# Will this change to a Trainium2 kernel pass its check?

The kernel runs 3 model parts in a row (switch, bloom560, glmedge) on the 8 cores of one Trainium2 chip. It is written with Tile and Bass and kept as a source tree under src/, which a build step joins into one file. The check builds it, runs it in the instruction-level simulator with the race detector on, and compares the outputs with a reference. The source before the change passes.

## The change

~~~diff
--- a/src/glmedge/sections.py
+++ b/src/glmedge/sections.py
@@ -1,12 +1,12 @@
 from src.bloom560 import mlp as bloom_mlp
 from src.bloom560.config import FT
 from src.common.order import finished, section
-from src.common.warm import touch
+from src.common.warm import touch, warm
 from src.glmedge import mlp
 def feed(k):
     with section(
         k, "glm_mlp",
-        pe="ps w3g w3u x4n x4 hid3 wd3 ident",
+        pe="ps w3g w3u x4n x4 hid3 wd3 ident zeros",
         act="ps gate3 x4 zeros",
         dve="ps gate3 hid3",
     ):
@@ -19,14 +19,16 @@
         bloom_mlp.round_own(k, 1, bloom_mlp.add_partial(k, 1))
         finished(k, k.pe, "hid2", "pr_1", "wd2_2", "wd2_3")
         mlp.down(k, mlp.gate_up(k, turned))
+        warm(k, 6, 2)
 def finish(k):
-    with section(k, "glm_sum", pe="ps same16 parts3_0 parts3_1 parts3_2 parts3_3 parts3_4 pick3 y1b_0 y1b_1", act="ps zeros", dve="ps"):
+    with section(k, "glm_sum", pe="ps same16 parts3_0 parts3_1 parts3_2 parts3_3 parts3_4 pick3 y1b_0 y1b_1 zeros", act="ps zeros", dve="ps"):
         touch(k, spare=6)
         for n in range(2):
             mlp.residual(k, n)
             mlp.add_up(k, n)
         for n in range(2, 5):
             mlp.residual(k, n)
+        warm(k, 5, 2)
         for n in range(2, 5):
             mlp.add_up(k, n)
 
~~~

## Review

The diff adds calls warm(k, 6, 2) and warm(k, 5, 2) and a new import from src.common.warm, and adds the tile zeros to two PE section lists. Where is warm defined, and which other callers use it?

~~~text
$ grep -rnE 'warm\(|import .*warm|common.warm|zeros' src
src/bloom560/sections.py:7:from src.common.warm import touch, warm
src/bloom560/sections.py:15:        pe="ps comb back_in ident z2 zeros vrows vquads wraw2 ba2 wext2 bx2",
src/bloom560/sections.py:16:        act="ps zeros y0b mv2 z2t",
src/bloom560/sections.py:20:        k.act.wait(k.nc.scalar, k.act(k.nc.scalar.activation(k.a.y0b[:, 767:768], k.a.zeros[:, 0:1], ACTF.Copy)))
src/bloom560/sections.py:24:        warm(k, 4, 2)
src/bloom560/sections.py:26:        warm(k, 4, 7)
src/bloom560/sections.py:33:        pe="ps ident wqkv2 zall2_0 zall2_1 zall2_2 zall2_3 vt2 qa2 qb2 k2 p2 pt2 v2 nat2 zeros",
src/bloom560/sections.py:34:        act="ps zeros bias2 qa2 vt2 v2 s2 negm2 p2 pt2 mix2",
src/bloom560/sections.py:41:        warm(k, 3, 6)
src/bloom560/sections.py:53:        pe="ps zeros ones brow2 ident y0b got2 wo2 z3 hid2 wu2_0 wu2_1 wu2_2 wu2_3 wd2_0 wd2_1",
src/bloom560/sections.py:54:        act="ps zeros mv2 shift2 z3 colv hid2 cols",
src/bloom560/sections.py:61:        warm(k, 2, 4)
src/bloom560/sections.py:102:        act="zeros colv w3u r3 gate3 y1r",
src/bloom560/front.py:4:from src.common.warm import warm
src/bloom560/front.py:30:    warm(k, 4, 12)
src/bloom560/outproj.py:5:from src.common.warm import warm
src/bloom560/outproj.py:23:    warm(k, 3, 8)
src/switch/experts.py:44:def down(k, hid, zeros, got):
src/switch/experts.py:46:    k.pool.wait(nc.tensor, zeros)
src/switch/sections.py:8:from src.common.warm import touch, warm
src/switch/sections.py:14:        pe="ps ident zeros six x1all h1t w_raw qa1 qb1 k1 p1 pt1 v1 nat1 flip",
src/switch/sections.py:23:        warm(k, 3, 12)
src/switch/sections.py:44:        warm(k, 3, 5)
src/switch/sections.py:91:        pe="ps ident selg compact xo got1a got1b wo1 sel h1 zeros below mown owner mine ones split blocks nrowb six eight sloperow",
src/switch/sections.py:92:        act="ps zeros junk_s rr h1",
src/switch/sections.py:109:        warm(k, 6, 2)
src/switch/sections.py:113:        warm(k, 6, 6)
src/switch/sections.py:118:        pe="ps sent_in compact hc w_e_gate w_e_up hid1 w_e_down expand eo zeros",
src/switch/sections.py:119:        act="ps zeros colv hc relu1 eo back wraw2 wqkv2",
src/switch/sections.py:124:        warm(k, 6, 5)
src/switch/sections.py:136:        warm(k, 4, 14)
src/switch/outproj.py:3:from src.common.warm import warm
src/switch/outproj.py:35:    warm(k, 6, 4)
src/common/warm.py:2:def warm(k, bank, n):
src/common/warm.py:5:        k.nc.tensor.matmul(out, k.a.zeros[:, 0:128], k.a.zeros[:], start=True, stop=True)
src/common/warm.py:9:        nc.tensor.matmul(k.a.bank(bank)[0:1, 0:1], column(name), k.a.zeros[:, 0:1], start=True, stop=True)
src/common/warm.py:14:            last = eng.activation(cell, k.a.zeros[rows, 0:1], ACTF.Copy) if eng is nc.scalar else eng.memset(cell, 0.0)
src/common/constants.py:14:    ("zeros", [512], BF),
src/common/constants.py:18:ALL = "side ident flip below blocks ones zeros count pos16 counti row16 same16 owner"
src/common/constants.py:24:    g.memset(a.zeros[:], 0.0)
(49 lines in all)
~~~

The grep places warm at src/common/warm.py:2 with a matmul from k.a.zeros at line 5, and its printed callers in bloom560 and switch pass banks 2, 3, 4 and 6. What do warm and touch do with a bank, and which semaphores do they count?

~~~text
$ cat -n src/common/warm.py | sed -n '1,40p'
1	from src.common.kernel import ACTF
2	def warm(k, bank, n):
3	    out = k.a.bank(bank) if isinstance(bank, int) else bank
4	    for _ in range(n):
5	        k.nc.tensor.matmul(out, k.a.zeros[:, 0:128], k.a.zeros[:], start=True, stop=True)
6	def touch(k, pe="", act="", dve="", bank=7, spare=6):
7	    nc, column = k.nc, k.a.first_column
8	    for name in pe.split():
9	        nc.tensor.matmul(k.a.bank(bank)[0:1, 0:1], column(name), k.a.zeros[:, 0:1], start=True, stop=True)
10	    for names, eng, c, row in ((act, nc.scalar, k.act, 0), (dve, nc.vector, k.dve, 32)):
11	        cells = [column(name) for name in names.split()] + ([] if spare is None else [k.a.bank(spare)[row : row + 1, 0:1]])
12	        for cell in cells:
13	            rows = slice(0, 128) if cell.shape[0] == 128 else slice(row, row + 1)
14	            last = eng.activation(cell, k.a.zeros[rows, 0:1], ACTF.Copy) if eng is nc.scalar else eng.memset(cell, 0.0)
15	        c.wait(eng, c(last))
16	    return k.dve.n
~~~

The earlier grep showed touch imported next to warm, and the diff uses section and finished from src.common.order. How does a section order accesses to PSUM and the listed tiles?

~~~text
$ cat -n src/common/order.py | sed -n '1,60p'
1	from contextlib import contextmanager
2	class Counter:
3	    def __init__(self, tc, name, engine):
4	        self.sem, self.engine, self.n = tc.alloc_semaphore(name), engine, 0
5	        self.seen = {}
6	    def __call__(self, ins, by=1):
7	        ins.then_inc(self.sem, by)
8	        self.n += by
9	        return self.n
10	    def wait(self, engine, tick):
11	        if tick > self.seen.get(engine, 0):
12	            engine.wait_ge(self.sem, tick)
13	            self.seen[engine] = tick
14	    def reset(self):
15	        self.n, self.seen = 0, {}
16	def finished(k, counter, *names, before=0):
17	    k.early.setdefault((counter.sem, counter.n - before), []).extend(getattr(k.a, x)[:] for x in names)
18	@contextmanager
19	def section(k, name, **uses):
20	    counters = dict(pe=k.pe, act=k.act, dve=k.dve, pool=k.pool)
21	    for c in counters.values():
22	        c.reset()
23	    k.stream.reset()
24	    k.early, done = {}, {}
25	    with k.tc.tile_critical(name=name, done=done):
26	        yield
27	        for which, names in uses.items():
28	            c = counters[which]
29	            assert c.n, (name, which)
30	            done.setdefault((c.sem, c.n), []).extend(getattr(k.a, x)[:] for x in names.split())
31	        for key, tensors in (*k.early.items(), *k.stream.done.items()):
32	            done.setdefault(key, []).extend(tensors)
~~~

The diff places both warm calls in src/glmedge/sections.py. What stands around them, before and after each hunk?

~~~text
$ cat -n src/glmedge/sections.py | sed -n '1,60p'
1	from src.bloom560 import mlp as bloom_mlp
2	from src.bloom560.config import FT
3	from src.common.order import finished, section
4	from src.common.warm import touch
5	from src.glmedge import mlp
6	def feed(k):
7	    with section(
8	        k, "glm_mlp",
9	        pe="ps w3g w3u x4n x4 hid3 wd3 ident",
10	        act="ps gate3 x4 zeros",
11	        dve="ps gate3 hid3",
12	    ):
13	        touch(k, act="y2_1 y2_3", dve="y2_0 y2_2 y2_4", spare=None)
14	        finished(k, k.act, "y2_1", "y2_3")
15	        finished(k, k.dve, "y2_0", "y2_2", "y2_4")
16	        turned = mlp.turn(k)
17	        k.nc.scalar.preload_act_table_set("silu_and_others")
18	        bloom_mlp.down(k, 0, 1, range(10, FT))
19	        bloom_mlp.round_own(k, 1, bloom_mlp.add_partial(k, 1))
20	        finished(k, k.pe, "hid2", "pr_1", "wd2_2", "wd2_3")
21	        mlp.down(k, mlp.gate_up(k, turned))
22	def finish(k):
23	    with section(k, "glm_sum", pe="ps same16 parts3_0 parts3_1 parts3_2 parts3_3 parts3_4 pick3 y1b_0 y1b_1", act="ps zeros", dve="ps"):
24	        touch(k, spare=6)
25	        for n in range(2):
26	            mlp.residual(k, n)
27	            mlp.add_up(k, n)
28	        for n in range(2, 5):
29	            mlp.residual(k, n)
30	        for n in range(2, 5):
31	            mlp.add_up(k, n)
~~~

The diff calls mlp.gate_up, mlp.down, mlp.residual and mlp.add_up from src/glmedge. Which PSUM banks do these write and read, and what waits guard them?

~~~text
$ cat -n src/glmedge/mlp.py | sed -n '1,80p'
1	from src.common.arena import BF
2	from src.common.columns import eight
3	from src.common.kernel import ACTF, ALU
4	from src.common.order import finished
5	from src.glmedge.config import FT, KT, PIECES
6	BANKS = (2, 7, 3, 4, 5)
7	class Fold:
8	    def __init__(self, k, w):
9	        self.k, self.w, self.ticks = k, w, {}
10	    def multiply(self, tiles=range(KT), on_dve=False):
11	        k, s, v, w = self.k, self.k.nc.scalar, self.k.nc.vector, self.w
12	        for t in tiles:
13	            x, g = w[:, 0, t, :], eight(k.a, "glmedge_g_m", t)
14	            self.ticks[t] = (k.dve, k.dve(v.tensor_scalar_mul(x, x, g))) if on_dve else (k.act, k.act(s.activation(x, x, ACTF.Copy, scale=g)))
15	    def add(self, tiles=range(KT), done=0):
16	        k, v, w = self.k, self.k.nc.vector, self.w
17	        for t in tiles:
18	            if t >= done:
19	                counter, tick = self.ticks[t]
20	                counter.wait(v, tick)
21	            last = v.scalar_tensor_tensor(w[:, 0, t, :], w[:, 1, t, :], eight(k.a, "glmedge_g_m", t, 1), w[:, 0, t, :], op0=ALU.mult, op1=ALU.add)
22	        k.dve(last)
23	def turn(k):
24	    nc, a, act = k.nc, k.a, k.act
25	    ticks = []
26	    for half, bank in enumerate((5, 6)):
27	        out = a.bank(bank, dtype=BF)[:, 0:512]
28	        for t in range(4):
29	            last = nc.tensor.transpose(out[:, 128 * t : 128 * t + 128], a.x4n[:, 4 * half + t :: KT], a.ident[:])
30	        k.pe.wait(nc.scalar, k.pe(last))
31	        ticks.append(act(nc.scalar.copy(a.x4[:, 4 * half : 4 * half + 4, :], out.rearrange("p (k r) -> p k r", k=4))))
32	    return ticks
33	def gate_up(k, turned):
34	    nc, a, pe, v, s, dve, act = k.nc, k.a, k.pe, k.nc.vector, k.nc.scalar, k.dve, k.act
35	    hid = a.hid3[:].rearrange("p m t -> p (m t)")
36	    ticks = []
37	    for i, w in enumerate((a.w3g, a.w3u)):
38	        for first, n in ((0, 4), (4, 2)):
39	            for m in range(first, first + n):
40	                out = a.bank(3 + 2 * i + first // 4)[:, 128 * (m % 4) : 128 * (m % 4) + 128]
41	                for t in range(KT):
42	                    act.wait(nc.tensor, turned[i or t // 4])
43	                    last = nc.tensor.matmul(out, w[:, 0, t, m::FT], a.x4[:, t, :], start=t == 0, stop=t == KT - 1)
44	            tick = pe(last)
45	            pe.wait(v if i else s, tick)
46	            lo, hi = 128 * first, 128 * (first + n)
47	            if i == 0:
48	                gate = act(s.activation(a.gate3[:, lo:hi], a.bank(3 + first // 4)[:, 0 : hi - lo], ACTF.Silu))
49	            else:
50	                act.wait(v, gate)
51	                ticks.append(dve(v.tensor_tensor(hid[:, lo:hi], a.gate3[:, lo:hi], a.bank(5 + first // 4)[:, 0 : hi - lo], op=ALU.mult)))
52	    return ticks
53	def down(k, hid):
54	    nc, a, pe = k.nc, k.a, k.pe
55	    for n, cols in enumerate(PIECES):
56	        out = a.bank(BANKS[n])[:, 0 : cols.stop - cols.start]
57	        for m in range(FT):
58	            k.dve.wait(nc.tensor, hid[m // 4])
59	            last = nc.tensor.matmul(out, a.hid3[:, m, :], a.wd3[:, m, cols], start=m == 0, stop=m == FT - 1)
60	        eng, c, copy = (nc.scalar, k.act, nc.scalar.copy) if n % 2 else (nc.vector, k.dve, nc.vector.tensor_copy)
61	        pe.wait(eng, pe(last))
62	        c(copy(getattr(a, f"part3_{n}")[:], out), by=2)
63	        finished(k, c, f"part3_{n}", before=1)
64	def rows(n):
65	    return slice(32 * (n // 2), 32 * (n // 2) + 16)
66	def pieces(k):
67	    return [(getattr(k.a, f"y2_{n}")[rows(n), :], cols) for n, cols in enumerate(PIECES)]
68	def total(k, n):
69	    return k.a.bank(n % 2)[rows(n), 0 : PIECES[n].stop - PIECES[n].start]
70	def residual(k, n):
71	    cols, y1b = slice(PIECES[n].start % 1024, (PIECES[n].stop - 1) % 1024 + 1), (k.a.y1b_0, k.a.y1b_1)
72	    k.nc.tensor.matmul(total(k, n), k.a.pick3[0:32, :], y1b[cols.start // 512][0:32, cols.start % 512 : (cols.stop - 1) % 512 + 1], start=True, stop=False)
73	def add_up(k, n):
74	    nc, a = k.nc, k.a
75	    tick = k.pe(nc.tensor.matmul(total(k, n), a.same16[:], getattr(a, f"parts3_{n}")[:], start=False, stop=True))
76	    eng, c, copy = (nc.scalar, k.act, nc.scalar.copy) if n % 2 else (nc.vector, k.dve, nc.vector.tensor_copy)
77	    k.pe.wait(eng, tick)
78	    c(copy(getattr(a, f"y2_{n}")[rows(n), :], total(k, n)), by=2)
79	    finished(k, c, f"y2_{n}", before=1)
~~~

In feed the added warm writes bank 6 after the last counted matmul of down (mlp.py 59-61), while order.py 28-30 signs ps and zeros off at k.pe.n. Finish begins with touch(spare=6), whose scalar and vector cells lie in bank 6. Hazards: uncounted writes to bank 6 across sections; bank 6 against gate_up's reader at mlp.py 51; bank 5 in finish against earlier readers; zeros freed early. How does tile_critical treat done and the entry of the next section?

~~~text
$ grep -rnE 'tile_critical|critical' lib/concourse
(library or docs, not printed)
~~~

The files read so far do not show what runs between feed and finish of src/glmedge/sections.py, nor who else handles the psum tile ps. Where are they called, and where are ps and bank set?

~~~text
$ grep -rnE 'feed\(|finish\(|def bank|\bps\b.*=|sections|tile_critical|BANKS' src
src/bloom560/sections.py:114:def feed(k):
src/bloom560/mlp.py:6:BANKS = ((None, 2, 7, 3), (4, 5, 6, 3))
src/bloom560/mlp.py:10:    for g, number in enumerate(BANKS[side]):
src/bloom560/mlp.py:59:    k.dve(k.nc.vector.tensor_copy((k.a.y1b_0, k.a.y1b_1)[half][:], k.a.ps[:, lo:hi]), by=2)
src/bloom560/mlp.py:63:    return k.pe(k.nc.tensor.matmul(k.a.ps[:, lo:hi], k.a.ident[:], (k.a.pr_0, k.a.pr_1)[half][:], start=False, stop=True, skip_group_check=True))
src/bloom560/outproj.py:10:        nc.tensor.matmul(a.ps[:, lo:hi], a.ones[0:1, :], a.brow2[0:1, 0, lo:hi], start=True, stop=False, skip_group_check=True)
src/bloom560/outproj.py:12:        nc.tensor.matmul(a.ps[:, lo:hi], a.ident[:], a.y0b[:, at : at + hi - lo], start=False, stop=False, skip_group_check=True)
src/bloom560/outproj.py:18:            last = nc.tensor.matmul(a.ps[:, lo:hi], a.got2[:, r, :], a.wo2[:, r, lo:hi], start=False, stop=r == 7, skip_group_check=True)
src/bloom560/outproj.py:33:    first = dve(v.tensor_scalar(a.z3[:, 0:512], a.ps[:, 0:512], a.mv2[:, 0:1], a.mv2[:, 1:2], op0=ALU.subtract, op1=ALU.mult))
src/bloom560/outproj.py:35:    second = act(s.activation(a.z3[:, 512:1024], a.ps[:, 512:1024], ACTF.Identity, bias=a.shift2[:], scale=a.mv2[:, 1:2]))
src/switch/fallback.py:36:            nc.tensor.matmul(a.ps[:, lo:hi], a.ident[:], a.fterm[:, i, lo:hi], start=False, stop=i == 1, skip_group_check=True)
src/switch/route.py:17:    nc, a, ps = k.nc, k.a, k.a.bank(7)
src/switch/route.py:19:    nc.tensor.matmul(ps[:, 0:8], a.below[:], a.mown[:], start=True, stop=True)
src/switch/route.py:20:    nc.tensor.matmul(ps[:, 16:17], a.owner[:].rearrange("p d j -> p (d j)"), a.mine[:, 0:1], start=True, stop=True)
src/switch/route.py:21:    return k.pe(nc.tensor.matmul(ps[0:1, 64:128], a.ones[:, 0:1], a.split[:].rearrange("p r c -> p (r c)"), start=True, stop=True))
src/switch/route.py:23:    nc, a, v, dve, pe, ps = k.nc, k.a, k.nc.vector, k.dve, k.pe, k.a.bank(7)
src/switch/route.py:28:    ranks = dve(v.scalar_tensor_tensor(a.rank[:], ps[:, 0:8], 1.0, a.mown[:], op0=ALU.add, op1=ALU.mult))
src/switch/route.py:30:    before = pe(nc.tensor.matmul(ps[:, 17:18], a.blocks[:], a.nrowb[:, 0:1], start=True, stop=True))
src/switch/outproj.py:8:        k.nc.tensor.matmul(k.a.ps[:, lo:hi], k.a.ident[:], k.a.xo[:, lo:hi], start=True, stop=False)
src/switch/outproj.py:12:        k.nc.tensor.matmul(k.a.ps[:, lo:hi], k.a.got1a[:, r, :], k.a.wo1[:, r, lo:hi], start=False, stop=r == 7)
src/switch/outproj.py:19:            last = nc.tensor.matmul(a.ps[rows, lo:hi], a.got1b[64:128, r, :], a.wo1[64:128, r // 2, lo:hi], start=False, stop=r >= 6, skip_group_check=True)
src/switch/outproj.py:39:    act.wait(nc.tensor, act(s.activation(a.h1[:, 512:D], a.ps[:, 512:D], ACTF.Copy, scale=a.rr[:, 0:1])))
src/switch/combine.py:7:            last = nc.tensor.matmul(a.ps[:, lo:hi], a.comb[:, h, :], a.back_in[:, h, lo:hi], start=False, stop=h == 1, skip_group_check=True)
src/schedule.py:2:from src.bloom560 import sections as bloom
src/schedule.py:5:from src.glmedge import sections as glm
src/schedule.py:6:from src.switch import sections as switch
src/schedule.py:42:        bloom.feed(k)
src/schedule.py:48:            glm.feed(k)
src/schedule.py:53:            glm.finish(k)
src/common/arena.py:25:        self.ps = nc.alloc_psum_tensor("ps", [128, 4096], F32)
src/common/arena.py:31:    def bank(self, b, n=1, dtype=F32):
src/common/order.py:25:    with k.tc.tile_critical(name=name, done=done):
src/glmedge/sections.py:6:def feed(k):
src/glmedge/sections.py:22:def finish(k):
src/glmedge/sections.py:23:    with section(k, "glm_sum", pe="ps same16 parts3_0 parts3_1 parts3_2 parts3_3 parts3_4 pick3 y1b_0 y1b_1", act="ps zeros", dve="ps"):
src/glmedge/mlp.py:6:BANKS = (2, 7, 3, 4, 5)
src/glmedge/mlp.py:56:        out = a.bank(BANKS[n])[:, 0 : cols.stop - cols.start]
src/glmedge/front.py:20:        last = v.tensor_tensor(a.x3r[0:32, lo:hi], a.ps[0:32, lo:hi], a.brow2[0:32, 1, lo:hi], op=ALU.add)
~~~

The library grep pointed to the declaration of tile_critical at lib/concourse/tile_rust.pyi 849, and the source grep placed ps as one PSUM tensor at src/common/arena.py:25. How does a section with done start and finish, and does it cover instructions issued after the signed counter value?

~~~text
$ cat -n lib/concourse/tile_rust.pyi | sed -n '845,915p'
(library or docs, not printed)
~~~

The source grep shows glm.feed at src/schedule.py:48 and glm.finish at line 53. Which steps stand between them, so which engine work might order the uncounted warm matmuls before the touch cells in bank 6?

~~~text
$ cat -n src/schedule.py | sed -n '1,70p'
1	from concourse import mybir
2	from src.bloom560 import sections as bloom
3	from src.common.exchange import Blocks, Rows, exchange, on_rank0, relay
4	from src.glmedge import mlp as glm_mlp
5	from src.glmedge import sections as glm
6	from src.switch import sections as switch
7	from src.switch.fallback import fallback, read_flag
8	HEADS, ROWS = "R p S t -> S p R t", "R (S j) a f -> S (R j) a f"
9	def run(k):
10	    a = k.a
11	    y0, y1 = Rows(k, [a.y0b], k.outs[0]), Rows(k, [a.y1b_0, a.y1b_1], k.outs[1])
12	    y2 = Blocks(k, glm_mlp.pieces(k), a.y2all, k.outs[2])
13	    with k.tc.manual_schedule():
14	        switch.attend(k)
15	        exchange(k, [(a.got1a[0:64], a.mix1a[0:64]), (a.got1b[64:128], a.mix1b[64:128])], rearrange=HEADS)
16	        switch.dispatch(k)
17	        exchange(k, [(a.sent_in[:], a.sent[:])], rearrange=ROWS, sizes=dict(j=16))
18	        switch.expert(k)
19	        quarters = (a.zall2_0, a.zall2_1, a.zall2_2, a.zall2_3)
20	        with relay(k, [a.back_in[:], *(x[:] for x in quarters)], []) as to:
21	            to.send(a.back_in[:], a.back[:], rearrange=ROWS, sizes=dict(j=16))
22	            to.settle()
23	            fallback(k, read_flag(k))
24	            bloom.begin(k)
25	            for b, out in enumerate(quarters):
26	                to.send(out[:].rearrange("p r k t -> p r (k t)"), a.z2t[:, b, :, :].rearrange("p k t -> p (k t)"), repeat="R p f -> S p R f")
27	        bloom.attend(k)
28	        y0.own()
29	        exchange(k, [(a.got2[:], a.mix2[:])], rearrange=HEADS)
30	        bloom.project(k)
31	        outs = [a.h3p[:], a.prq3[0:32, :], a.pr_0[:], a.x4n[:], a.pr_1[:]]
32	        with relay(k, outs, [y0.moves()]) as to:
33	            to.swap([(a.h3p[:], a.h3t[:])])
34	            to.move(y0.moves())
35	            bloom.neighbour(k)
36	            to.swap([(a.prq3[0:32, :], a.pq3[32:64, :])])
37	            to.swap([(a.pr_0[:], a.pp_0[:])])
38	            bloom.rows(k)
39	            to.send(a.x4n[:], a.z4[1:32:2, :], repeat="R j f -> S (R j) f")
40	            to.settle()
41	            to.swap([(a.pr_1[:], a.pp_1[:])])
42	        bloom.feed(k)
43	        on_rank0(k, y0.store)
44	        parts = [(getattr(a, f"parts3_{n}")[:], getattr(a, f"part3_{n}")[:]) for n in range(len(glm_mlp.PIECES))]
45	        with relay(k, [out for out, _ in parts], [y1.moves(0), y1.moves(1), y2.moves()]) as to:
46	            to.move(y1.moves(0))
47	            on_rank0(k, lambda: y1.store(0))
48	            glm.feed(k)
49	            to.move(y1.moves(1))
50	            on_rank0(k, lambda: (y1.store(1), y1.own()))
51	            for part in parts:
52	                to.send(*part, rearrange="R (S j) f -> S (R j) f", sizes=dict(j=16))
53	            glm.finish(k)
54	            y2.own()
55	            to.move(y2.moves())
56	        on_rank0(k, y2.store, mybir.EngineType.Activation)
~~~

The stub lines declare the done argument but do not show what it covers. schedule.py 45-53 puts y1 moves, y1.own and the sends of part3 between feed and finish, none of them a tensor-engine wait in those lines. Which docs pages state what a section with done promises, and how its semaphores and tail instructions are treated?

~~~text
$ grep -rnE 'done=|done\b.*(section|semaphore|critical)|tile_critical' docs
(library or docs, not printed)
~~~

The docs grep pointed to docs/trainium-docs/programming-models/02-tile.md lines 118 to 160 for sections with done, shared ordering between Tile and the kernel, and the cases in which drains stay. What holds the next section back there: the signed counts alone, or also each engine's own drain, and does the count cover later tensor-engine instructions?

~~~text
$ cat -n docs/trainium-docs/programming-models/02-tile.md | sed -n '134,166p'
(library or docs, not printed)
~~~

The docs lines answered it: done removes the entry wait and the exit drain. The drains stay, with a warning, if the dict omits a tensor that is written in the context or has been placed by hand through alloc_sbuf_tensor_at, or if a sem_clear or dma_reset stands in the body. Tile makes code after the section, where it depends on what the body did with a listed tile, wait for the values under which the tile is listed. A value of k.pe.n does not cover matmuls issued after that tick. Between feed and finish the schedule calls on_rank0 and the move and send of the relay opened at line 45, all imported from src/common/exchange.py. Does any of them make the tensor engine signal after the added warm, which could still order the bank 6 writes before touch?

~~~text
$ cat -n src/common/exchange.py | sed -n '1,80p'
1	from contextlib import contextmanager
2	from concourse import mybir
3	from concourse.replica_groups import get_cc_xor_peer_info
4	from src.common.arena import BF
5	from src.common.kernel import CORES
6	def exchange(k, parts, **pattern):
7	    sent = k.nc.gpsimd.remote_dma_broadcast_local_sem_inc * len(parts)
8	    with k.tc.collective(replica_groups=CORES, shared_outs=[out for out, _ in parts], sems=len(parts) + 1) as cc:
9	        local, sems = cc.sems[0], cc.sems[1:]
10	        for (out, in_), sem in zip(parts, sems):
11	            inc = cc.remote_dma_broadcast_einops(out, in_, remote_sem=sem, local_sem=local, **pattern)
12	            cc.wait_inc(sem, inc, acquire=[out])
13	        cc.wait_inc(local, sent, acquire_for_writing=[in_ for _, in_ in parts], block_collective=True)
14	class Relay:
15	    def __init__(self, k, cc):
16	        self.k, self.cc, self.sems, self.leaving, self.moved = k, cc, list(cc.sems), [], []
17	        self.sent, self.gone = self.take(2)
18	    def take(self, n):
19	        taken, self.sems = self.sems[:n], self.sems[n:]
20	        return taken
21	    def swap(self, pairs):
22	        cc, sems = self.cc, self.take(len(pairs))
23	        for arm in self.k.tc.SwitchCoreId([mybir.EngineType.Pool], n=128):
24	            peer, back = (get_cc_xor_peer_info(x, 1, node_id_4=arm.node_id_4) for x in (arm.logical, arm.logical ^ 1))
25	            for (out, in_), sem in zip(pairs, sems):
26	                cc.remote_dma(out, in_, remote_sem=sem, pid=peer.peer_pid, routing_id=peer.peer_routing_id, dma_engine_mask=engines(peer, in_))
27	            for (out, in_), sem in zip(pairs, sems):
28	                cc.wait_inc(sem, engines(back, in_).bit_count(), acquire=[out])
29	    def send(self, out, in_, **pattern):
30	        (sem,) = self.take(1)
31	        self.cc.wait_inc(sem, self.cc.remote_dma_broadcast_einops(out, in_, remote_sem=sem, local_sem=self.sent, **pattern), acquire=[out])
32	        self.leaving.append(in_)
33	    def settle(self):
34	        if self.leaving:
35	            inc = self.k.nc.gpsimd.remote_dma_broadcast_local_sem_inc * len(self.leaving)
36	            self.cc.wait_inc(self.sent, inc, acquire_for_writing=self.leaving, block_collective=True)
37	        self.leaving = []
38	    def move(self, moves):
39	        n, cc = len(moves), self.cc
40	        sems = self.take(min(n, 2))
41	        for arm in self.k.tc.SwitchCoreId([mybir.EngineType.Pool], n=128):
42	            rank = arm.logical % 8
43	            info = lambda of, r: get_cc_xor_peer_info(of, r, node_id_4=arm.node_id_4)
44	            total = lambda i: sum(engines(info(arm.logical ^ r, r), moves[i][0], i, n).bit_count() for r in range(1, 8))
45	            for i, (part, _, place) in enumerate(moves if rank else ()):
46	                peer = info(arm.logical, rank)
47	                cc.remote_dma(place(rank), part, remote_sem=sems[-(i == n - 1)], local_sem=self.gone, pid=peer.peer_pid, routing_id=peer.peer_routing_id, dma_engine_mask=engines(peer, part, i, n))
48	            for sem, which in zip(sems, (range(n - 1), [n - 1])[-len(sems) :] if not rank else ()):
49	                cc.wait_inc(sem, sum(map(total, which)), acquire=[moves[i][1] for i in which])
50	        self.moved += [(part, i, n) for i, (part, _, _) in enumerate(moves)]
51	    def end(self):
52	        self.settle()
53	        for arm in self.k.tc.SwitchCoreId([mybir.EngineType.Pool], n=128) if self.moved else ():
54	            rank = arm.logical % 8
55	            if rank:
56	                peer = get_cc_xor_peer_info(arm.logical, rank, node_id_4=arm.node_id_4)
57	                left = sum(engines(peer, part, i, n).bit_count() for part, i, n in self.moved)
58	                self.cc.wait_inc(self.gone, left, acquire_for_writing=[part for part, _, _ in self.moved])
59	@contextmanager
60	def relay(k, outs, moves):
61	    sems = len(outs) + sum(min(len(call), 2) for call in moves) + 2
62	    outs = outs + [every for call in moves for _, every, _ in call]
63	    with k.tc.collective(replica_groups=CORES, shared_outs=outs, sems=sems, stream="swap") as cc:
64	        to = Relay(k, cc)
65	        yield to
66	        to.end()
67	def on_rank0(k, work, *engines):
68	    for arm in k.tc.SwitchCoreId([mybir.EngineType.SP, *engines], n=128):
69	        if arm.logical % 8 == 0:
70	            work()
71	def engines(peer, part, i=0, of=1):
72	    bits = [1 << b for b in range(16) if peer.peer_dma_mask >> b & 1]
73	    n = max(1, min(part.shape[0] // 4, len(bits)))
74	    if n < len(bits):
75	        n = min(n, len(bits) // min(of, 4))
76	    first = n * i % len(bits)
77	    return sum(bits[first : first + n])
78	class Rows:
79	    def __init__(self, k, tiles, out):
80	        rows, at, self.k, self.parts = out[:, :].rearrange("(b r j) f -> b r j f", b=4, r=8), 0, k, []
~~~

Exchange.py answered it: its waits go through collective semaphores, and its core switches name Pool and SP; no shown line makes the tensor engine signal after the added warm. Open: the uncounted bank 6 writes against the cells of touch in finish. Does the check report a race there?

## Verdict

1. The change adds two zero matmuls into bank 6 at the end of feed and two into bank 5 inside finish, and lists zeros under pe. 2. Bank 6 inside feed: the vector engine reads it at mlp.py 51, and down waits for those ticks at line 58 before the warm. Closed. 3. Bank 5 in finish: down writes it for n=4 and a counted vector copy reads it (mlp.py 60-62); ps is listed under dve. The open sums lie in banks 0 and 1 (line 69), and counted add_up matmuls follow the warm on the tensor engine. Likely safe. 4. Bank 6 at the end of feed: warm.py 5 attaches no increment. The last tensor-engine tick is in down (mlp.py 61), so order.py 30 lists ps and zeros at a value reached before the warm. Section done values replace the exit drain here, so later users of ps wait for that value and for the act and dve values that list ps, none of which follows the warm. 5. Finish begins with touch(spare=6): scalar writes row 0 and vector writes row 32 of bank 6 (warm.py 10-14), while the warm writes all its rows. Before, the last feed matmul was counted. Now nothing read orders these writes: schedule.py 49-52 and exchange.py show collective semaphores and Pool or SP switches, without a tensor-engine signal after the warm. Elapsed time through the sends is no order. This risk weighs most and comes out as a data race.

Forecast: data race.

## The check

~~~text
tile_stack_switch_bloom560_glmedge.py: 40 modules, 1963 lines
E   concourse.bass_interp.WorkerRaceCondition: Worker process crashed during simulation: 1 (exit code 1), 2 (exit code 1), 3 (exit code 1), 4 (exit code 1), 5 (exit code 1), 6 (exit code 1), 7 (exit code 1), 8 (exit code 1)
E   Worker 1 raised bass_rust.PsumBankConflict: PSUM bank conflict (core 0): DVE WRITE(ps) and the earlier PE WRITE(ps) both use PSUM bank 6, partitions 32-63, and nothing orders them: the earlier instruction is PE instruction #1585 and engine DVE is only synchronized with PE instructions through #1583. Two engines may not access one 2048-byte PSUM bank within the same 32-partition quadrant at the same time, reads included and whether or not their bytes overlap (here partitions 0-127 on PE and 32-32 on DVE): the bank is one single-ported RAM per partition and the hardware does not arbitrate. On trn2 the NEFF runs to completion and NRT reports TRAINIUM_NC_ERROR_TYPE_PSUM_COLLISION (NRT_EXEC_COMPLETED_WITH_ERR, code 1004), a colliding read can return corrupted data and a colliding Activation or DVE write is mostly dropped; measured for every pairing of a PE write, an Activation read or write and a DVE read or write in one block, clean across quadrants and across banks. Order the two with a semaphore wait, or put them on different banks. (neuron-cc's scheduler fences such pairs, in a pa
E   Prior Instruction I-4827 :  PE Matmult out=[dt.float32@ps_set+3072:[[4096, 128], [1, 512]]] in=[dt.bfloat16@timed_kernel/zeros_104_set:[[512, 128], [1, 512]], dt.bfloat16@timed_kernel/zeros_104_set:[[512, 128], [1, 128]]] start_tensor_calc=True stop_tensor_calc=True tile_size=(128, 128) tile_position=(0, 0)  layer=timed_kernel
E   Current Instruction I-5032 : DVE Memset wait:S[DMAHOSTGEN2_88]>=24 out=[dt.float32@ps_set+134144:[[4096, 1], [1, 1]]] mode=Const constant=0  update:S[dve]++1 layer=timed_kernel
E   Prior WRITE AP: PhysicalAccessPattern(ap=[[4096, 128], [1, 512]], offset=3072, dtype=dt.float32, dynamic_ap_info=None, memref='ps', memsetref='ps_set', shape_register=None, bass_ap=None)
E   Current WRITE AP: PhysicalAccessPattern(ap=[[4096, 1], [1, 1]], offset=134144, dtype=dt.float32, dynamic_ap_info=None, memref='ps', memsetref='ps_set', shape_register=None, bass_ap=None)
E   Prior Instruction Traceback:
E     File "test_sim_stack_switch_bloom560_glmedge.py", line 1161, in test_tile_stack_switch_bloom560_glmedge
E       _rtest()
E     File "test_sim_stack_switch_bloom560_glmedge.py", line 867, in test_tile_stack_switch_bloom560_glmedge
E       _ret = tile_stack_switch_bloom560_glmedge_kernel(tc, ins, outs)
E     File "src/main.py:32, in tile_stack_switch_bloom560_glmedge_kernel
E       schedule__run(k)
E     File "src/schedule.py:48, in schedule__run
E       glmedge_sections__feed(k)
E     File "src/glmedge/sections.py:22, in glmedge_sections__feed
E       common_warm__warm(k, 6, 2)
E     File "src/common/warm.py:5, in common_warm__warm
E       k.nc.tensor.matmul(out, k.a.zeros[:, 0:128], k.a.zeros[:], start=True, stop=True)
E   Current Instruction Traceback:
E     File "test_sim_stack_switch_bloom560_glmedge.py", line 1161, in test_tile_stack_switch_bloom560_glmedge
E       _rtest()
E     File "test_sim_stack_switch_bloom560_glmedge.py", line 867, in test_tile_stack_switch_bloom560_glmedge
E       _ret = tile_stack_switch_bloom560_glmedge_kernel(tc, ins, outs)
E     File "src/main.py:32, in tile_stack_switch_bloom560_glmedge_kernel
E       schedule__run(k)
E     File "src/schedule.py:53, in schedule__run
E       glmedge_sections__finish(k)
E     File "src/glmedge/sections.py:25, in glmedge_sections__finish
E       common_warm__touch(k, spare=6)
E     File "src/common/warm.py:14, in common_warm__touch
E       last = eng.activation(cell, k.a.zeros[rows, 0:1], common_kernel__ACTF.Copy) if eng is nc.scalar else eng.memset(cell, 0.0)
E   (The other workers' errors are in this exception's `raised`, and on stderr.)
1 failed
~~~

## Finding the cause

The check answered the open question: vector memset I-5032 at touch conflicts with matmul I-4827 of warm(k, 6, 2) in bank 6. Vector is synchronized with tensor instructions through #1583, and the conflicting one is #1585. Does counting the last warm matmul on k.pe, which moves the value that lists ps, remove this conflict?

The message names a PSUM bank conflict in bank 6 of ps: a tensor-engine matmul from warm.py 5, called at the end of feed, against the vector memset of touch at warm.py 14 in finish. Vector is synchronized through tensor instruction #1583; the conflicting matmul is #1585, two later, and warm(k, 6, 2) issues two matmuls. The last counted matmul of feed is that of down (mlp.py 59-61), since warm gives its matmuls no increment. Section in order.py 30 therefore lists ps at a k.pe value reached before the warm, and the memset of touch(k, spare=6) in finish is synchronized with the tensor engine no further than #1583, although it also waits for a DMA semaphore. The added line warm(k, 6, 2) set it off. Counting its last matmul makes the closing value cover both.

~~~diff
--- a/src/common/warm.py
+++ b/src/common/warm.py
@@ -2,7 +2,8 @@
 def warm(k, bank, n):
     out = k.a.bank(bank) if isinstance(bank, int) else bank
     for _ in range(n):
-        k.nc.tensor.matmul(out, k.a.zeros[:, 0:128], k.a.zeros[:], start=True, stop=True)
+        last = k.nc.tensor.matmul(out, k.a.zeros[:, 0:128], k.a.zeros[:], start=True, stop=True)
+    return last
 def touch(k, pe="", act="", dve="", bank=7, spare=6):
     nc, column = k.nc, k.a.first_column
     for name in pe.split():
--- a/src/glmedge/sections.py
+++ b/src/glmedge/sections.py
@@ -19,7 +19,7 @@
         bloom_mlp.round_own(k, 1, bloom_mlp.add_partial(k, 1))
         finished(k, k.pe, "hid2", "pr_1", "wd2_2", "wd2_3")
         mlp.down(k, mlp.gate_up(k, turned))
-        warm(k, 6, 2)
+        k.pe(warm(k, 6, 2))
 def finish(k):
     with section(k, "glm_sum", pe="ps same16 parts3_0 parts3_1 parts3_2 parts3_3 parts3_4 pick3 y1b_0 y1b_1 zeros", act="ps zeros", dve="ps"):
         touch(k, spare=6)
~~~

The kernel should build and the bank 6 conflict should be gone, because the value that lists ps now follows both warm matmuls. The warm in bank 5 of finish precedes counted add_up matmuls, so the check likely passes with outputs that match the reference.

~~~text
tile_stack_switch_bloom560_glmedge.py: 40 modules, 1964 lines
Relative error of output 0 in the simulator: 4.141e-03
Relative error of output 1 in the simulator: 6.899e-03
Relative error of output 2 in the simulator: 7.873e-03
1 passed
~~~

The fix was run again with one part left out at a time (lines of the changed kernel):
- src/common/warm.py:5: needed; without it: E   AttributeError: 'NoneType' object has no attribute 'then_inc'
- src/glmedge/sections.py:22: needed; without it: E   concourse.bass_interp.WorkerRaceCondition: Worker process crashed during simulation: 1 (exit code 1), 2 (exit code 1), 3 (exit code 1), 4 (exit code 1), 5 (exit code 1), 6 (exit code 1), 7 (exit c

## Why

At the end of feed in src/glmedge/sections.py, warm(k, 6, 2) issued two matmuls into bank 6 of ps without an increment. The last k.pe tick came from down in src/glmedge/mlp.py, so section in src/common/order.py listed ps under pe at a value reached before them. The check stopped at the vector memset of touch(k, spare=6) in finish with PsumBankConflict: DVE was synchronized with PE through #1583, the conflicting matmul was #1585. With k.pe(warm(k, 6, 2)) and warm returning its last matmul, the check passed; with the sections.py part left out, WorkerRaceCondition came back. To carry away: the touch of bank 6 in finish held when feed's last matmul carried a k.pe increment, and failed when two uncounted matmuls into that bank followed the last tick.

Read before the verdict: src/common/warm.py:1-40, src/common/order.py:1-60, src/glmedge/sections.py:1-60, src/glmedge/mlp.py:1-80, lib/concourse/tile_rust.pyi:845-915, src/schedule.py:1-70, docs/trainium-docs/programming-models/02-tile.md:134-166, src/common/exchange.py:1-80.
